# Will this change to a Trainium2 kernel pass its check?

The kernel runs 3 model parts in a row (gemma1b, dsv2, olmo1) on the 8 cores of one Trainium2 chip. It is written with Tile and Bass and kept as a source tree under src/, which a build step joins into one file. The check builds it, runs it in the instruction-level simulator with the race detector on, and compares the outputs with a reference. The source before the change passes.

## The change

~~~diff
--- a/src/dsv2/fold.py
+++ b/src/dsv2/fold.py
@@ -1,16 +1,16 @@
 from src.common import ffn
 from src.common.consts import ALU
 from src.dsv2.config import FIRST, OWN, SPLIT, TILES
-def _run(env, m, name, sums, tiles, a, z, bank, tick=None):
+def _run(env, m, name, sums, tiles, a, z, bank):
     nc, c = env.nc, env.c
     t, n = z - a, tiles.stop - tiles.start
     with env.lanes.section(name, [sums, m.x1, m.y1t, c.ident, bank]) as s:
-        full = ffn.fold(nc, s.pe, c.ident, bank[:, : n * t], lambda r: sums[:, r, :, :], tick)
+        full = ffn.fold(nc, s.pe, c.ident, bank[:, : n * t], lambda r: sums[:, r, :, :])
         y = bank[:, : n * t].rearrange("p (n t) -> p n t", n=n)
         nc.vector.wait_ge(s.pe.sem, full)
         s.dve.up(nc.vector.tensor_tensor(m.y1t[:, tiles, a:z], y, m.x1[:, tiles, a:z], ALU.add))
 def first(env, m):
-    _run(env, m, "dsv2.fold", m.sumsa, slice(0, TILES), 0, FIRST, env.banks[7], env.stream.tick)
+    _run(env, m, "dsv2.fold", m.sumsa, slice(0, TILES), 0, FIRST, env.banks[7])
 def second(env, m, half):
     tiles = slice(SPLIT * half, SPLIT * half + SPLIT)
     _run(env, m, "dsv2.fold", (m.sumsb0, m.sumsb1)[half], tiles, FIRST, OWN, env.banks[half])
--- a/src/olmo1/entry.py
+++ b/src/olmo1/entry.py
@@ -18,6 +18,7 @@
         cg = dve.up(nc.vector.tensor_tensor(m.cg[:], m.cen[:], norms.over_tokens(gain(c, "olmo1_g_a"), OWN), ALU.mult))
         nc.tensor.wait_ge(act.sem, sq)
         total = pe.up(norms.total(nc, c.ones, b[7][:, :OWN], lambda k: m.sq[:, k, :], TILES))
+        env.stream.tick()
         root = norms.root(nc, s, m.rs[:, :OWN], b[7][:, :OWN], c.eps[:, 2:3], (pe, total))
         nc.vector.wait_ge(act.sem, root)
         nc.vector.wait_ge(dve.sem, cg)
--- a/src/schedule.py
+++ b/src/schedule.py
@@ -157,13 +157,13 @@
         nc.scalar.preload_act_table_set(LOG_EXP)
         g_output.rows(env, g)
         d_fold.first(env, d)
+        o_entry.run(env, o, d.y1t)
+        r.gather(1, o.h[:])
         stream.gate()
         more = o_layer.loads(env, o)
         stream.batch(*more["qkv"][1:])
         stream.batch(more["k"][3])
         stream.batch(*more["v"])
-        o_entry.run(env, o, d.y1t)
-        r.gather(1, o.h[:])
         r.scatter(5, d.y1t[:, :, 0:6].rearrange("p (s n) t -> p s n t", s=8))
         r.to_rank0(6, g.nat[:48, :], g_output.place(y0))
         stream.batch(*more["wo"])
~~~

## Review

The change moves o_entry.run and r.gather(1) ahead of stream.gate and moves a tick from the fold into olmo1/entry.py. The first question is what stands in src/schedule.py around these lines and what runs before and after them.

~~~text
$ cat -n src/schedule.py | sed -n '100,179p'
100	        r.scatter(1, g.parta1[:])
101	        d_layer.pack(env, d)
102	        g_ffn.lift_piece(env, g, 0, 4)
103	        nc.scalar.preload_act_table_set(LOG_EXP)
104	        g_fold.run(env, g, second=False)
105	        stream.gate()
106	        more = d_layer.attention_loads(env, d)
107	        stream.batch(more["w_lift"], *more["w_o"])
108	        d_entry.run(env, d)
109	        r.gather(2, d.h0[:])
110	        r.gather(3, d.h1[:])
111	        d_latent.run(env, d)
112	        r.gather(4, d.lat[:])
113	        nc.scalar.preload_act_table_set(GELU)
114	        g_ffn.lift_piece(env, g, 4, 7, banks=(3, 4, 7))
115	        d_queries.products(env, d, 0)
116	        d_queries.products(env, d, 1)
117	        d_keys.rotary(env, d)
118	        d_queries.turn(env, d)
119	        stream.gate()
120	        stream.batch(*lifts[:2])
121	        d_keys.run(env, d)
122	    nc.scalar.preload_act_table_set(LOG_EXP)
123	    d_scores.run(env, d)
124	    d_mix.run(env, d)
125	def dsv2_out(env, d, g, o):
126	    with Round(env.tc, [d.sums0[:], d.sums1[:], d.hall20[:], d.hall21[:], g.sumsb[:]]) as r:
127	        r.scatter(0, d.part0[:])
128	        r.scatter(1, d.part1[:])
129	        g_ffn.lower_piece(env, g, 0, 9)
130	        r.scatter(4, g.partb[:])
131	        d_attn_out.run(env, d)
132	        d_ffn.prepare_lower(env, d)
133	        env.stream.gate()
134	        env.stream.batch(d_layer.lift_loads(env, d)[2])
135	        r.gather(2, d.h0[:])
136	        r.gather(3, d.h1[:])
137	        g_fold.run(env, g, second=True)
138	        env.nc.scalar.preload_act_table_set(SILU)
139	def dsv2_ffn(env, d, o):
140	    d_ffn.pack(env, d)
141	    d_ffn.pack_more(env, d)
142	    d_ffn.lift(env, d)
143	    env.stream.gate()
144	    env.stream.batch(*d_layer.lower_loads(env, d))
145	    more = o_layer.loads(env, o)
146	    env.stream.batch(*more["k"][:3])
147	    env.stream.batch(more["qkv"][0])
148	    d_ffn.lift_piece(env, d, 0, 2)
149	    d_ffn.lower(env, d)
150	def tail(env, g, d, o, outs):
151	    nc, tc, stream = env.nc, env.tc, env.stream
152	    y0, y1, y2 = g_output.buffer(env), d_output.buffers(env), o_output.buffer(env)
153	    into = [d.sumsa[:], o.hall[:], o.mixall[:], d.sumsb0[:], d.sumsb1[:], o.res[:], y0[:], y1[0][:], y1[1][:], y2[:]]
154	    with Round(tc, into) as r:
155	        r.scatter(0, d.parta[:])
156	        d_ffn.lift_piece(env, d, 2, 4)
157	        nc.scalar.preload_act_table_set(LOG_EXP)
158	        g_output.rows(env, g)
159	        d_fold.first(env, d)
160	        stream.gate()
161	        more = o_layer.loads(env, o)
162	        stream.batch(*more["qkv"][1:])
163	        stream.batch(more["k"][3])
164	        stream.batch(*more["v"])
165	        o_entry.run(env, o, d.y1t)
166	        r.gather(1, o.h[:])
167	        r.scatter(5, d.y1t[:, :, 0:6].rearrange("p (s n) t -> p s n t", s=8))
168	        r.to_rank0(6, g.nat[:48, :], g_output.place(y0))
169	        stream.batch(*more["wo"])
170	        nc.scalar.preload_act_table_set(SILU)
171	        for tile in range(4, 6):
172	            o_cache.run(env, o, tile - 4)
173	            d_ffn.lift_piece(env, d, tile, tile + 1)
174	        nc.scalar.preload_act_table_set(LOG_EXP)
175	        o_cache.run(env, o, 2, banks=(6, 7, 3))
176	        o_token.run(env, o)
177	        o_cache.run(env, o, 3, banks=(4, 3, 0))
178	        d_ffn.lower_piece(env, d, 0, 8)
179	        r.scatter(3, d.partb0[:])
~~~

Nothing printed yet shows what the tick and the gate of the stream do. This search asks where tick, gate and batch are defined, and where tick and gate are called, over the whole of src/.

~~~text
$ grep -rnE 'tick|\.gate\(|def gate|def batch|class Stream' src
src/gemma1b/queries.py:13:                    env.stream.tick()
src/gemma1b/fold.py:13:            full = ffn.fold(nc, pe, c.ident, b[7][:, first * t : last * t], lambda r: sums[:, r, :, :], None if second or first else env.stream.tick)
src/gemma1b/ffn.py:7:def _lift(nc, s, m, banks, tiles, hid, a, z, split=0, tick=None):
src/gemma1b/ffn.py:13:        ACT.Gelu_apprx_tanh, lambda i: m.act[:, i, :], lambda i: hid[: ROWS[i], i, :], 8 * (z - a), split, tick,
src/gemma1b/ffn.py:25:        ready = _lift(nc, s, m, b[0:6], TILES_ROWS, m.hida, 0, FIRST, SPLIT, env.stream.tick)
src/gemma1b/attn_out.py:15:                        env.stream.tick()
src/gemma1b/keys.py:14:                    env.stream.tick()
src/schedule.py:65:        stream.gate()
src/schedule.py:71:        stream.gate()
src/schedule.py:81:        stream.gate()
src/schedule.py:88:    stream.gate(ahead=True)
src/schedule.py:105:        stream.gate()
src/schedule.py:119:        stream.gate()
src/schedule.py:133:        env.stream.gate()
src/schedule.py:143:    env.stream.gate()
src/schedule.py:160:        stream.gate()
src/common/stream.py:1:class Stream:
src/common/stream.py:6:        self.pace, self.ticks, self.need = tc.alloc_semaphore("pace"), 0, 0
src/common/stream.py:7:    def tick(self):
src/common/stream.py:9:        self.ticks += 1
src/common/stream.py:10:    def gate(self, ahead=False):
src/common/stream.py:11:        self.need = self.ticks + ahead
src/common/stream.py:12:    def batch(self, *loads):
src/common/ffn.py:2:def lift(nc, s, banks, tiles, depth, gate, up, moving, act_fn, act, hidden, columns, split=0, tick=None):
src/common/ffn.py:16:                elif i == 0 and tick:
src/common/ffn.py:17:                    tick()
src/common/ffn.py:65:def fold(nc, pe, ident, into, parts, tick=None):
src/common/ffn.py:68:        if tick and r == 0:
src/common/ffn.py:69:            tick()
src/dsv2/queries.py:17:                env.stream.tick()
src/dsv2/fold.py:4:def _run(env, m, name, sums, tiles, a, z, bank, tick=None):
src/dsv2/fold.py:8:        full = ffn.fold(nc, s.pe, c.ident, bank[:, : n * t], lambda r: sums[:, r, :, :], tick)
src/dsv2/fold.py:13:    _run(env, m, "dsv2.fold", m.sumsa, slice(0, TILES), 0, FIRST, env.banks[7], env.stream.tick)
src/dsv2/ffn.py:10:def _lift(nc, s, m, banks, tiles, hid, moving, columns, split=0, tick=None):
src/dsv2/ffn.py:16:        ACT.Silu, lambda i: m.act[:, i, :], lambda i: hid[: HIDDEN_ROWS[i], i, :], columns, split, tick,
src/dsv2/ffn.py:32:        _lift(nc, s, m, b[0:6], TILES_ROWS, m.hida, moving, 8 * FIRST, SPLIT, env.stream.tick)
src/dsv2/attn_out.py:14:            full = ffn.fold(nc, pe, c.ident, into, lambda r: sums[:, r, :, :], None if i else env.stream.tick)
~~~

The first question is answered by schedule.py lines 158 to 169, and the search answered the second with the full list of ticks and gates. This read asks how tick, gate and batch use the semaphore pace.

~~~text
$ cat -n src/common/stream.py | sed -n '1,60p'
1	class Stream:
2	    DEPTH = 8
3	    def __init__(self, tc):
4	        self.tc, self.turn = tc, 0
5	        self.sems = [tc.alloc_semaphore(f"stream{i}") for i in range(self.DEPTH)]
6	        self.pace, self.ticks, self.need = tc.alloc_semaphore("pace"), 0, 0
7	    def tick(self):
8	        self.tc.nc.tensor.nop().then_inc(self.pace, 1)
9	        self.ticks += 1
10	    def gate(self, ahead=False):
11	        self.need = self.ticks + ahead
12	    def batch(self, *loads):
13	        sem = self.sems[self.turn % self.DEPTH]
14	        tensors = list({id(load[0]): load[0] for load in loads}.values())
15	        with self.tc.tile_critical(name=f"load{self.turn}", done={(sem, 16 * len(loads)): [t[:] for t in tensors]}):
16	            if self.need:
17	                self.tc.nc.sync.wait_ge(self.pace, self.need)
18	                self.need = 0
19	            for tensor, source, *dst in loads:
20	                self.tc.nc.sync.dma_start(dst[0] if dst else tensor[:], source).then_inc(sem, 16)
21	        self.turn += 1
22	    def run(self, batches):
23	        for loads in batches:
24	            self.batch(*loads)
25	def pieces(tensor, source, cuts, dst=None):
26	    dst = tensor[:] if dst is None else dst
27	    edges = [0, *cuts, source.shape[1]]
28	    return [(tensor, source[:, a:z, :], dst[:, a:z, :]) for a, z in zip(edges, edges[1:])]
~~~

The stream class has a semaphore pace whose count is ticks and whose wait is need. This read asks which accesses surround the new tick in olmo1/entry.py and what the section claims.

~~~text
$ cat -n src/olmo1/entry.py | sed -n '1,60p'
1	from src.common import norms
2	from src.common.consts import ALU, gain
3	from src.olmo1.config import OWN, TILES, WIDTH
4	def run(env, m, x):
5	    nc, lanes, c, b = env.nc, env.lanes, env.c, env.banks
6	    uses = [x, m.mean, m.cen, m.cg, m.sq, m.rs, m.h, c.ones, c.gain, c.eps, b[6], b[7]]
7	    with lanes.section("olmo.entry", uses) as s:
8	        pe, act, dve = s.pe, s.act, s.dve
9	        mine = x[:, :, :OWN]
10	        total = pe.up(norms.total(nc, c.ones, b[6][:, :OWN], lambda k: x[:, k, :OWN], TILES))
11	        nc.vector.wait_ge(pe.sem, total)
12	        mean = dve.up(nc.vector.tensor_scalar(m.mean[:], b[6][:, :OWN], -1.0 / WIDTH, None, ALU.mult))
13	        nc.vector.wait_ge(dve.sem, mean)
14	        cen = dve.up(nc.vector.tensor_tensor(m.cen[:], mine, norms.over_tiles(m.mean[:], TILES), ALU.add))
15	        nc.scalar.wait_ge(dve.sem, cen)
16	        sq = act.up(norms.squares(nc, m.sq[:], m.cen[:]))
17	        nc.vector.wait_ge(dve.sem, cen)
18	        cg = dve.up(nc.vector.tensor_tensor(m.cg[:], m.cen[:], norms.over_tokens(gain(c, "olmo1_g_a"), OWN), ALU.mult))
19	        nc.tensor.wait_ge(act.sem, sq)
20	        total = pe.up(norms.total(nc, c.ones, b[7][:, :OWN], lambda k: m.sq[:, k, :], TILES))
21	        root = norms.root(nc, s, m.rs[:, :OWN], b[7][:, :OWN], c.eps[:, 2:3], (pe, total))
22	        nc.vector.wait_ge(act.sem, root)
23	        nc.vector.wait_ge(dve.sem, cg)
24	        dve.up(nc.vector.tensor_tensor(m.h[:], m.cg[:], norms.over_tiles(m.rs[:, :OWN], TILES), ALU.mult))
~~~

The tick is a nop on nc.tensor that increments pace, and the first batch after a gate waits for it on nc.sync. The loads behind this gate are a part of o_layer.loads: qkv from index 1 on, k at index 3, v and wo; the others are batched at schedule.py lines 146 and 147. This read asks which tensors the loads of the OLMo layer fill.

~~~text
$ cat -n src/olmo1/layer.py | sed -n '1,40p'
1	from src.olmo1.config import CHUNK
2	def loads(env, m):
3	    rows = lambda name: env.ins["olmo1_" + name].rearrange("(k p) n -> p k n", p=128)
4	    cache = lambda name: env.ins["olmo1_" + name].rearrange("b h s e -> s (b h) e")
5	    k, wo = cache("k_past"), rows("w_o")
6	    return {
7	        "k": [(t, k[:, CHUNK * i : CHUNK * i + CHUNK, :]) for i, t in enumerate((m.k0, m.k1, m.k2, m.k3))],
8	        "qkv": [(m.wq, rows("w_q")), (m.wk, rows("w_k")), (m.wv, rows("w_v"))],
9	        "v": [(m.v, cache("v_past"))],
10	        "wo": [(m.wo0, wo[:, 0:8, :]), (m.wo1, wo[:, 8:16, :])],
11	    }
~~~

This search asks in which file the tiles sumsa, y1t, cen and hall receive their offsets, and where the names w_k and w_v occur.

~~~text
$ grep -rnE 'y1t|sumsa|\bcen\b|\bhall\b|w_k|w_v|w_qkv' src
src/olmo1/layer.py:8:        "qkv": [(m.wq, rows("w_q")), (m.wk, rows("w_k")), (m.wv, rows("w_v"))],
src/olmo1/plan.py:11:    "cen": (A + 11552, [128, 16, 6], F32),
src/olmo1/plan.py:16:    "hall": (A + 13280, [128, 8, 16, 6], BF16),
src/olmo1/token.py:5:    uses = [m.hall, m.wq, m.wk, m.wv, m.qk, m.turned, m.qr, m.vt, m.prod, c.turn64, c.gain, *b[:3]]
src/olmo1/token.py:13:                    last = nc.tensor.matmul(bank[:, at : at + SEQS], w[:, k, 128 * h : 128 * h + 128], m.hall[:, :, k, :], start=k == 0, stop=k == TILES - 1)
src/olmo1/entry.py:6:    uses = [x, m.mean, m.cen, m.cg, m.sq, m.rs, m.h, c.ones, c.gain, c.eps, b[6], b[7]]
src/olmo1/entry.py:14:        cen = dve.up(nc.vector.tensor_tensor(m.cen[:], mine, norms.over_tiles(m.mean[:], TILES), ALU.add))
src/olmo1/entry.py:15:        nc.scalar.wait_ge(dve.sem, cen)
src/olmo1/entry.py:16:        sq = act.up(norms.squares(nc, m.sq[:], m.cen[:]))
src/olmo1/entry.py:17:        nc.vector.wait_ge(dve.sem, cen)
src/olmo1/entry.py:18:        cg = dve.up(nc.vector.tensor_tensor(m.cg[:], m.cen[:], norms.over_tokens(gain(c, "olmo1_g_a"), OWN), ALU.mult))
src/main.py:12:        "olmo1_w_q": columns, "olmo1_w_k": columns, "olmo1_w_v": columns, "olmo1_w_o": columns,
src/gemma1b/layer.py:7:    return [[(m.wk, runs("w_k"))], [(m.wv, runs("w_v"))], [(m.wq, runs("w_q"))], [(m.wo, rows(env, "w_o"))]]
src/gemma1b/plan.py:52:    "sumsa0": (A + 20544, [128, 8, 5, 32], BF16),
src/gemma1b/plan.py:53:    "sumsa1": (A + 23104, [128, 8, 4, 32], BF16),
src/gemma1b/fold.py:8:    parts = [(0, TILES, m.sumsb)] if second else [(0, SPLIT, m.sumsa0), (SPLIT, TILES, m.sumsa1)]
src/schedule.py:91:    stream.batch(more["w_kv"])
src/schedule.py:98:    with Round(tc, [g.sumsa0[:], g.sumsa1[:], d.hall0[:], d.hall1[:], d.latall[:]]) as r:
src/schedule.py:153:    into = [d.sumsa[:], o.hall[:], o.mixall[:], d.sumsb0[:], d.sumsb1[:], o.res[:], y0[:], y1[0][:], y1[1][:], y2[:]]
src/schedule.py:165:        o_entry.run(env, o, d.y1t)
src/schedule.py:167:        r.scatter(5, d.y1t[:, :, 0:6].rearrange("p (s n) t -> p s n t", s=8))
src/dsv2/queries.py:5:    hall = (m.hall0, m.hall1)[half]
src/dsv2/queries.py:9:        last = nc.tensor.matmul(b[n][:, :256], w, hall[:, :, j, :], start=k == 0, stop=k == TILES - 1)
src/dsv2/output.py:7:    with env.lanes.section("dsv2.rows", [m.y1t, c.ident, nat, bank]) as s:
src/dsv2/output.py:8:        leave.rows(env.nc, s, [bank], c.ident, lambda k: m.y1t[:, SPLIT * half + k, :], OWN, SPLIT, nat)
src/dsv2/layer.py:5:    loads = {name: (w, rows(env, name)) for w, name in ((m.wkv, "w_kv"), (m.wq, "w_q"), (m.lift, "w_lift"))}
src/dsv2/plan.py:51:    "sumsa": (A + 24768, [128, 8, 16, 6], BF16),
src/dsv2/plan.py:56:    "y1t": (A + 51232, [128, 16, 32], BF16),
src/dsv2/fold.py:7:    with env.lanes.section(name, [sums, m.x1, m.y1t, c.ident, bank]) as s:
src/dsv2/fold.py:11:        s.dve.up(nc.vector.tensor_tensor(m.y1t[:, tiles, a:z], y, m.x1[:, tiles, a:z], ALU.add))
src/dsv2/fold.py:13:    _run(env, m, "dsv2.fold", m.sumsa, slice(0, TILES), 0, FIRST, env.banks[7], env.stream.tick)
src/dsv2/ffn.py:39:    for hall, out in ((m.hall20, m.ha0), (m.hall21, m.ha1)):
src/dsv2/ffn.py:40:        with env.lanes.section("dsv2.pack", [hall, out]) as s:
src/dsv2/ffn.py:41:            s.dve.up(nc.vector.tensor_copy(out[:].rearrange("p n (c t) -> p c n t", c=8), hall[:, :, :, :FIRST]))
src/dsv2/ffn.py:45:        for i, hall in enumerate((m.hall20, m.hall21)):
src/dsv2/ffn.py:47:            s.dve.up(nc.vector.tensor_copy(dst, hall[:, :, :, FIRST:]))
~~~

The OLMo tiles cen and hall lie at A plus 11552 and A plus 13280. This read asks where the other entry tiles and the load targets wk, wv, k3 and v lie.

~~~text
$ cat -n src/olmo1/plan.py | sed -n '1,60p'
1	from src.common.arena import BF16, F32, WEIGHT as W, WORK as A
2	TABLE = {
3	    **{f"k{i}": (W + 71232 + 6144 * i, [128, 24, 128], BF16) for i in range(4)},
4	    "v": (W + 46656, [128, 96, 128], BF16),
5	    "wq": (W + 95808, [128, 16, 256], BF16),
6	    "wk": (W + 104000, [128, 16, 256], BF16),
7	    "wv": (W + 138496, [128, 16, 256], BF16),
8	    "wo0": (W + 112192, [128, 8, 256], BF16),
9	    "wo1": (W + 146688, [128, 8, 256], BF16),
10	    "mean": (A + 11520, [128, 6], F32),
11	    "cen": (A + 11552, [128, 16, 6], F32),
12	    "cg": (A + 11936, [128, 16, 6], F32),
13	    "sq": (A + 12320, [128, 16, 6], BF16),
14	    "rs": (A + 12512, [128, 8], F32),
15	    "h": (A + 12544, [128, 16, 6], BF16),
16	    "hall": (A + 13280, [128, 8, 16, 6], BF16),
17	    "qk": (A + 14816, [128, 192], BF16),
18	    "turned": (A + 15200, [128, 192], F32),
19	    "qr": (A + 15968, [128, 192], BF16),
20	    "vt": (A + 16352, [128, 96], F32),
21	    "prod": (A + 16736, [128, 96], F32),
22	    "s": (A + 17120, [128, 96], F32),
23	    "st": (A + 17504, [128, 16], F32),
24	    "p": (A + 17568, [128, 128], BF16),
25	    "inv": (A + 17824, [128, 96], F32),
26	    "pt": (A + 18336, [128, 96], BF16),
27	    "new": (A + 18528, [128, 128], F32),
28	    "t": (A + 19040, [128, 96], F32),
29	    "mix": (A + 19424, [128, 2, 48], BF16),
30	    "mixall": (A + 52256, [128, 8, 2, 48], BF16),
31	    "res": (A + 30400, [128, 8, 2, 6], BF16),
32	    "resp": (A + 30592, [128, 2, 48], BF16),
33	    "x": (A + 30784, [128, 256], BF16),
34	    "y": (A + 31296, [128, 256], BF16),
35	}
~~~

The tiles use plain offsets from A and W, which come from arena.py. This read asks where A and W lie and how the tiles are placed.

~~~text
$ cat -n src/common/arena.py | sed -n '1,60p'
1	from types import SimpleNamespace
2	from concourse import mybir
3	BF16, F32 = mybir.dt.bfloat16, mybir.dt.float32
4	CONST, WORK, WEIGHT, END = 0, 7936, 62016, 212800
5	class Arena:
6	    def __init__(self, nc, stack):
7	        self.nc = nc
8	        self.base = -(-nc.sbuf_base // 64) * 64
9	        self.slab = stack.enter_context(nc.sbuf_tensor("arena", [128, END // 4], F32, align_bytes=64))
10	        assert nc.sbuf_base - self.base >= END, (nc.sbuf_base, self.base)
11	        self.banks = [stack.enter_context(nc.psum_tensor(f"bank{i}", [128, 512], F32)) for i in range(8)]
12	    def lay(self, prefix, table):
13	        out = {}
14	        for name, (at, shape, dtype) in table.items():
15	            size = 2 if dtype == BF16 else 4
16	            for n in shape[1:]:
17	                size *= n
18	            assert at % 32 == 0 and at + size <= END, (prefix, name, at, size)
19	            out[name] = self.nc.alloc_sbuf_tensor_at(f"{prefix}_{name}", shape, dtype, offset=self.base + at)
20	        return SimpleNamespace(**out)
21	def half(bank):
22	    return bank[:, :].bitcast(BF16)
~~~

The start of src/schedule.py was not printed. This read asks how the schedule opens and which rounds precede the tail.

~~~text
$ cat -n src/schedule.py | sed -n '34,99p'
34	from src.common.env import Env
35	from src.common.exchange import Round, on_rank0
36	def run(tc, ins, outs, stack):
37	    nc = tc.nc
38	    env = Env(tc, ins, stack)
39	    g = env.arena.lay("gemma", g_plan.TABLE)
40	    d = env.arena.lay("dsv2", d_plan.TABLE)
41	    o = env.arena.lay("olmo", o_plan.TABLE)
42	    t = setup.place(nc, env.arena)
43	    with tc.manual_schedule():
44	        gemma_attention(env, g, d, t)
45	        gemma_ffn(env, g, d)
46	        dsv2_attention(env, d, g, o)
47	        dsv2_out(env, d, g, o)
48	        dsv2_ffn(env, d, o)
49	        tail(env, g, d, o, outs)
50	def gemma_attention(env, g, d, t):
51	    nc, tc, stream = env.nc, env.tc, env.stream
52	    nc.sync.dma_start(env.c.ident32[:], t.tables[:, 0:128])
53	    setup.load_first(nc, env.ins, env.c, t)
54	    pid = nc.sync.partition_id()
55	    g_entry.load(nc, env.ins, g, pid)
56	    setup.load_own(nc, env.ins, env.c, t, pid)
57	    *first, wq, wo = g_layer.attention_loads(env, g)
58	    stream.run(first)
59	    with Round(tc, [g.hq[:], g.kvall[:], g.ysums0[:], g.ysums1[:], g.hall0[:], g.hall1[:]]) as r:
60	        g_entry.root(env, g)
61	        g_entry.run(env, g, t)
62	        r.scatter(0, g.hmine[:])
63	        setup.fill_first(nc, env.lanes, env.arena, env.c, t)
64	        g_keys.run(env, g)
65	        stream.gate()
66	        stream.batch(*wq)
67	        r.gather(1, g.kvo[:])
68	        setup.mask(nc, env.lanes, env.c, t)
69	        g_entry.residual(env, g)
70	        g_queries.run(env, g)
71	        stream.gate()
72	        stream.batch(*wo)
73	        lifts = g_layer.lift_loads(env, g)
74	        stream.run([load] for load in lifts[:2])
75	        setup.load_rest(nc, env.ins, env.c, t)
76	        g_scores.run(env, g)
77	        g_mix.run(env, g)
78	        r.scatter(2, g.yhead0[:])
79	        r.scatter(3, g.yhead1[:])
80	        g_attn_out.run(env, g)
81	        stream.gate()
82	        stream.batch(lifts[2])
83	        r.gather(4, g.h20[:])
84	        r.gather(5, g.h21[:])
85	        setup.fill_rest(nc, env.lanes, env.arena, env.c, t)
86	def gemma_ffn(env, g, d):
87	    stream = env.stream
88	    stream.gate(ahead=True)
89	    stream.run(g_layer.lower_loads(env, g))
90	    more = d_layer.attention_loads(env, d)
91	    stream.batch(more["w_kv"])
92	    stream.batch(more["w_q"])
93	    d_ffn.prepare(env, d)
94	    g_ffn.first(env, g)
95	def dsv2_attention(env, d, g, o):
96	    nc, tc, stream = env.nc, env.tc, env.stream
97	    lifts = d_layer.lift_loads(env, d)
98	    with Round(tc, [g.sumsa0[:], g.sumsa1[:], d.hall0[:], d.hall1[:], d.latall[:]]) as r:
99	        r.scatter(0, g.parta0[:])
~~~

manual_schedule stands at schedule.py line 43, so engine orders likely follow the text. The hazards named are: a PE wait for a gated load before the moved tick (deadlock), bytes of loads over entry tiles, pace counts met by other ticks, and a lost reader wait of the loads. Each order hazard depends on what manual_schedule promises. This search asks where docs/trainium-docs/programming-models states the rules of a manual schedule.

~~~text
$ grep -rnE '[Mm]anual.schedule' docs/trainium-docs/programming-models
(library or docs, not printed)
~~~

The loads of wk, wv, k3 and v cover W+46656 to W+71232, W+89664 to W+95808, W+104000 to W+112192 and W+138496 to W+146688. This read asks which Gemma tiles lie there or under the entry tiles.

~~~text
$ cat -n src/gemma1b/plan.py | sed -n '1,70p'
1	from src.common.arena import BF16, F32, WEIGHT as W, WORK as A
2	TABLE = {
3	    "wk": (W, [128, 9, 256], BF16),
4	    "wv": (W + 4608, [128, 9, 256], BF16),
5	    "wq": (W + 9216, [128, 9, 256], BF16),
6	    "wo": (W + 13824, [128, 2, 1152], BF16),
7	    "gate": (W + 22080, [128, 9, 864], BF16),
8	    "up": (W + 37632, [128, 9, 864], BF16),
9	    "down": (W + 53184, [128, 7, 1152], BF16),
10	    "xo": (A, [128, 1152], BF16),
11	    "xt": (A + 2304, [128, 9, 48], F32),
12	    "sq": (A + 4032, [128, 9, 48], BF16),
13	    "xg": (A + 4896, [128, 9, 48], F32),
14	    "rs": (A + 49600, [128, 48], F32),
15	    "kprod": (A + 6624, [128, 4, 48], F32),
16	    "ksq": (A + 7392, [128, 2, 48], BF16),
17	    "krs": (A + 7584, [128, 48], F32),
18	    "kvo": (A + 7776, [128, 4, 48], BF16),
19	    "kvall": (A + 8160, [128, 8, 4, 48], BF16),
20	    "hmine": (A + 11232, [128, 8, 9, 24], BF16),
21	    "hq": (A + 39712, [128, 8, 9, 24], BF16),
22	    "vt": (A + 47008, [128, 2, 384], BF16),
23	    "v": (A + 43168, [128, 3, 256], BF16),
24	    "qprod": (A + 15168, [128, 4, 192], F32),
25	    "qsq": (A + 18240, [128, 2, 192], BF16),
26	    "qrs": (A + 19008, [128, 192], F32),
27	    "qt": (A + 19776, [128, 2, 192], BF16),
28	    "sm": (A + 20544, [128, 2, 384], F32),
29	    "p": (A + 23616, [128, 2, 384], BF16),
30	    "inv": (A + 25152, [128, 192], F32),
31	    "qraw": (A + 25920, [128, 2, 192], F32),
32	    "kraw": (A + 27456, [128, 2, 48], F32),
33	    "pt": (A + 28224, [128, 3, 192], BF16),
34	    "st": (A + 29376, [128, 16], F32),
35	    "mix": (A + 29440, [128, 2, 192], BF16),
36	    "yhead0": (A + 15168, [128, 8, 5, 24], BF16),
37	    "yhead1": (A + 17088, [128, 8, 4, 24], BF16),
38	    "ysums0": (A + 49792, [128, 8, 5, 24], BF16),
39	    "ysums1": (A + 51712, [128, 8, 4, 24], BF16),
40	    "t": (A + 30208, [128, 9, 48], F32),
41	    "h20": (A + 31936, [128, 5, 48], BF16),
42	    "h21": (A + 32416, [128, 4, 48], BF16),
43	    "x1": (A + 45280, [128, 9, 48], F32),
44	    "hall0": (A + 32800, [128, 8, 5, 48], BF16),
45	    "hall1": (A + 36640, [128, 8, 4, 48], BF16),
46	    "act": (A, [128, 3, 256], F32),
47	    "hida": (A + 3072, [128, 7, 256], BF16),
48	    "hidb": (A + 52096, [128, 7, 128], BF16),
49	    "parta0": (A + 6912, [128, 8, 5, 32], BF16),
50	    "parta1": (A + 9472, [128, 8, 4, 32], BF16),
51	    "partb": (A, [128, 8, 9, 16], BF16),
52	    "sumsa0": (A + 20544, [128, 8, 5, 32], BF16),
53	    "sumsa1": (A + 23104, [128, 8, 4, 32], BF16),
54	    "sumsb": (A + 49792, [128, 8, 9, 16], BF16),
55	    "fold": (A + 11520, [128, 9, 32], F32),
56	    "fsq": (A + 12672, [128, 9, 32], BF16),
57	    "nat": (A + 26304, [128, 1152], BF16),
58	}
~~~

The Gemma plan showed down over W+53184, inside the bytes of v, and fold and fsq over the entry tiles. Line 184 of docs/trainium-docs/programming-models/02-tile.md says that inside a manual schedule's region without engines= every engine issues in written order. This read asks which further rules of manual schedules bear on the written order.

~~~text
$ cat -n docs/trainium-docs/programming-models/02-tile.md | sed -n '176,205p'
(library or docs, not printed)
~~~

By the page's lines 182 to 208, the default scheduler keeps the written order inside the region, on each listed engine by itself, and on every engine if engines= is left out. Does the changed kernel pass?

## Verdict

1. The counted nop on tensor moves from the fold, where ffn.fold called it at r equal to 0, to after the second total of olmo1/entry.py. The entry and r.gather(1) move ahead of the gated loads.
2. Deadlock: schedule.py line 43 keeps written order on each engine. Sync waits for pace; the nop waits for the entry's Square, hence y1t, the fold and scatter 0. These are written before the gate, and the entry reads no gated load. Closed.
3. Pace count: stream.py line 11 reads ticks at the gate, after entry.run now emits its tick. One tick left and one came, both on tensor in written order; the grep shows no later gate. Closed.
4. Memory: the entry tiles span A+11520 to A+12736 (12544 plus 16*6*2), and hall starts at A+13280. With A=7936 and W=62016 the gated loads start at W+46656, far above. Older readers of the load bytes, such as Gemma's down at W+53184, keep Tile's alias waits, and the nop is later than before. Closed, as far as their sections list them; those lists were not read.
5. Collectives: gather 1 still precedes scatter 5. The collective's internals were not read; open, but weighed small.
6. The weightiest risk, a deadlock through the later tick, likely does not fire: the loads start later.

Forecast: passes.

## The check

~~~text
tile_stack_gemma1b_dsv2_olmo1.py: 49 modules, 1681 lines
Relative error of output 0 in the simulator: 5.006e-03
Relative error of output 1 in the simulator: 6.580e-03
Relative error of output 2 in the simulator: 7.499e-03
1 passed
~~~

## What the pass rests on

The check passed, with relative errors of 5.006e-03, 6.580e-03 and 7.499e-03, so the changed kernel passes. The safety likely rests on the order on tensor: the counted nop stands in the entry, ahead of the tensor readers of the gated loads. What happens when the nop, with the same count, stands behind the first transposes of k3 in cache.py?

The counted nop in olmo1/entry.py stands on tensor before the first reader of a gated load, so sync reaches its pace value without needing those loads. The edits keep the count and the wait, and move the nop behind the first eight transposes of k3 in olmo1/cache.py. Tensor then needs k3, and likely earlier wk in the token section, before it can increment pace, while sync needs pace before it starts these loads. The kernel should end in a deadlock of the run.

~~~diff
--- a/src/olmo1/cache.py
+++ b/src/olmo1/cache.py
@@ -14,6 +14,8 @@
             for i in range(8):
                 end = nc.tensor.transpose(bank[:, 128 * i : 128 * i + 128], keys[:, at + i, :], c.ident[:, :])
             full = pe.up(end)
+            if chunk == 3 and g == 0:
+                env.stream.tick()
             dst = keys[:, at : at + 8, :].rearrange("p n e -> p (n e)")
             if (g + chunk) % 2:
                 nc.vector.wait_ge(pe.sem, full)
--- a/src/olmo1/entry.py
+++ b/src/olmo1/entry.py
@@ -18,7 +18,6 @@
         cg = dve.up(nc.vector.tensor_tensor(m.cg[:], m.cen[:], norms.over_tokens(gain(c, "olmo1_g_a"), OWN), ALU.mult))
         nc.tensor.wait_ge(act.sem, sq)
         total = pe.up(norms.total(nc, c.ones, b[7][:, :OWN], lambda k: m.sq[:, k, :], TILES))
-        env.stream.tick()
         root = norms.root(nc, s, m.rs[:, :OWN], b[7][:, :OWN], c.eps[:, 2:3], (pe, total))
         nc.vector.wait_ge(act.sem, root)
         nc.vector.wait_ge(dve.sem, cg)
--- a/src/schedule.py
+++ b/src/schedule.py
@@ -159,7 +159,7 @@
         d_fold.first(env, d)
         o_entry.run(env, o, d.y1t)
         r.gather(1, o.h[:])
-        stream.gate()
+        stream.gate(ahead=True)
         more = o_layer.loads(env, o)
         stream.batch(*more["qkv"][1:])
         stream.batch(more["k"][3])
~~~

A deadlock of the run is likely: sync should wait for semaphore pace at the gated batch, and tensor for a stream semaphore of a load behind it; the build likely accepts the kernel, and likely no race is reported.

~~~text
tile_stack_gemma1b_dsv2_olmo1.py: 49 modules, 1682 lines
E   concourse.bass_interp.DeadlockException: Deadlock detected!
Core 1 deadlocked waiting for Sem125 (pace), sem=8 is_ge 9 in I-8885
Core 1 deadlocked waiting for Sem105 (lane_pe1), sem=40 is_ge 48 in I-9548
Core 1 deadlocked waiting for Sem113 (lane_pe3), sem=46 is_ge 49 in I-8952
Core 1 deadlocked waiting for Sem113 (lane_pe3), sem=46 is_ge 47 in I-8950
Core 1 deadlocked waiting for Sem117 (stream0), sem=32 is_ge 64 in I-2942
(cores stuck: [0, 1, 2, 3, 4, 5, 6, 7]; every core's waits and its program are in check.log)
1 failed
~~~

## Why

In the version that passed, src/schedule.py writes o_entry.run, with the nop on tensor that increments pace, ahead of stream.gate(); the gate counts that tick, and the entry reads none of the loads behind it. The try kept the count but moved the nop behind the first eight k3 transposes in src/olmo1/cache.py, hence also behind o_token.run, which reads wk and wv. It deadlocked with pace at 8 against 9 and stream0 at 32 against 64. The missing 32 equals two loads of 16, which fits the gated batch of wk and wv; the message names no tensor. The runs isolate neither memory nor collectives. The kernel passed with the counted nop written ahead of o_token.run, in the fold or in the entry, and deadlocked with it behind o_token.run and the first k3 transposes.

Read before the verdict: src/schedule.py:100-179, src/common/stream.py:1-60, src/olmo1/entry.py:1-60, src/olmo1/layer.py:1-40, src/olmo1/plan.py:1-60, src/common/arena.py:1-60, src/schedule.py:34-99, src/gemma1b/plan.py:1-70, docs/trainium-docs/programming-models/02-tile.md:176-205.
